# Will this change to a Trainium2 kernel pass its check?

The kernel runs 3 model parts in a row (gemma, jetmoe, whisper) on the 8 cores of one Trainium2 chip. It is written with Tile and Bass and kept as a source tree under src/, which a build step joins into one file. The check builds it, runs it in the instruction-level simulator with the race detector on, and compares the outputs with a reference. The source before the change passes.

## The change

~~~diff
--- a/src/common/exchange.py
+++ b/src/common/exchange.py
@@ -81,7 +81,7 @@
         self._sent()
         self.unread.append((lane, EVERY_PAIR, [src for _, src in every]))
         return Arrival(self, slot, EVERY_PAIR, [dst for dst, _ in every])
-    def root(self, place, src, landing, tracked=False, settle=False):
+    def root(self, place, src, landing, tracked=False):
         slot, lane, topology = self.arrivals.pop(0), None if tracked else self._lane(), self.net.topology
         self.unread_by_root += [] if tracked else [(lane, src)]
         for arm, rank in topology.arms(POOL):
@@ -93,9 +93,13 @@
             self.cc.remote_dma(
                 place(rank), src, remote_sem=slot, pid=root.pnc, routing_id=root.rid, dma_engine_mask=mask, **how
             )
-            for sent_on, source in self.unread_by_root if settle else ():
-                self.cc.wait_inc(sent_on, mask.bit_count(), acquire_for_writing=[source])
         self._sent()
+    def settle_root(self):
+        for arm, rank in self.net.topology.arms(POOL):
+            if rank:
+                count = self.net.topology.engines(arm, 0).bit_count()
+                for sent_on, source in self.unread_by_root:
+                    self.cc.wait_inc(sent_on, count, acquire_for_writing=[source])
     def _settle_oldest(self):
         lane, count, sources = self.unread.pop(0)
         self.cc.wait_inc(lane, count, acquire_for_writing=sources, block_collective=True)
--- a/src/jetmoe/combine.py
+++ b/src/jetmoe/combine.py
@@ -62,7 +62,7 @@
             return near[ts(rank % 2, OWN), rank // 2, :]
         return far[0][ts(rank - IN_SBUF[i], OWN), :]
     landing = [near[:], *(rows[:, :] for rows in far)]
-    k.ex.root(place, near[0:OWN, 0, :], landing, settle=i == len(BATCHES) - 1)
+    k.ex.root(place, near[0:OWN, 0, :], landing)
 def store(k, i):
     cols, n = batch_columns(i), IN_SBUF[i] * QOWN
     out = k.out[:, cols].rearrange("(b q) f -> b q f", b=TB)
--- a/src/jetmoe/order.py
+++ b/src/jetmoe/order.py
@@ -108,6 +108,8 @@
     sum_batch(k, LAST)
     collect(k, LAST)
 def end(k):
+    k.map.free("rows", "early", "arrive")
+def settle(k):
     k.ex.settle()
-    k.map.free("rows", "early", "send", "arrive")
+    k.ex.settle_root()
 
~~~

## Review

The diff moves the root waits on unread_by_root out of root() into settle_root, and drops "send" from the free in end. What do lines 80 to 115 of src/jetmoe/order.py do in fall_back, in the routed parts and in end?

~~~text
$ cat -n src/jetmoe/order.py | sed -n '80,115p'
80	def fall_back(k):
81	    with k.tc.If(k.overflows > 0, label="dense"):
82	        dense(k)
83	def gate_projection(k, *hand_over):
84	    place_experts(k)
85	    k.p = Pipeline(k)
86	    open_exchange(k, *hand_over)
87	    gate_section(k, k.p)
88	def up_projection(k):
89	    arrivals = shared_gather(k)
90	    place_routed(k)
91	    up_section(k, k.p)
92	    for arrival in arrivals:
93	        arrival.wait()
94	    place_send(k)
95	def rows(k):
96	    down_section(k, k.p)
97	    k.map.free("sg", "hs_all")
98	    shared_rows_exchange(k)
99	    k.arrivals = [send_rows(k, i) for i in range(LAST)]
100	def last_rows(k):
101	    last_rows_section(k, k.p)
102	    k.map.free(*(f"slot{i}" for i in range(RING)), "routed")
103	    k.arrivals.append(send_rows(k, LAST))
104	def collect_first(k):
105	    for i in range(LAST):
106	        collect(k, i)
107	def last_sums(k):
108	    sum_batch(k, LAST)
109	    collect(k, LAST)
110	def end(k):
111	    k.ex.settle()
112	    k.map.free("rows", "early", "send", "arrive")
~~~

Where over the whole of src/ do settle, end, unread_by_root and the root sends appear, so that the caller of the new settle function can be identified?

~~~text
$ grep -rnE 'settle|\bend\(|\bend\b|unread|\.root\(|order\.' src
src/jetmoe/down.py:74:def piece_slots(k, first, end):
src/jetmoe/down.py:75:    return k.ring.holding(2 * N_PIECES + first, 2 * N_PIECES + end)
src/jetmoe/order.py:110:def end(k):
src/jetmoe/order.py:111:    k.ex.settle()
src/jetmoe/plan.py:33:def add_slots(k, end):
src/jetmoe/plan.py:34:    for n in range(len(k.ring.slots), end):
src/jetmoe/loads.py:17:def load_ring(k, first, end, window=None):
src/jetmoe/loads.py:18:    k.stream.section(f"ring{first}", [k.ring.feed(first, k.pieces[first:end], window)])
src/jetmoe/combine.py:65:    k.ex.root(place, near[0:OWN, 0, :], landing, settle=i == len(BATCHES) - 1)
src/whisper/mlp.py:95:    k.ex.root(lambda rank: k.OUT[:, rank, :], k.yc[:], [k.OUT[:]], tracked=True)
src/whisper/order.py:95:    bg.settle()
src/whisper/order.py:101:    k.bg.settle()
src/whisper/order.py:105:    k.bg.settle()
src/whisper/order.py:144:    k.ex.settle()
src/schedule.py:7:from src.gemma.order_mlp import down_tile, end as end_gemma, first_units, last_share, other_units
src/schedule.py:12:    begin_start, collect_first, end, fall_back, first_part, fourth_part, gate_projection, gather, last_rows, last_sums,
src/schedule.py:23:def early_pieces(j, end):
src/schedule.py:25:    add_slots(j, end)
src/schedule.py:26:    load_ring(j, first, end, window=2)
src/schedule.py:107:    end(j)
src/gemma/order_mlp.py:36:    k.ex.settle()
src/gemma/order_mlp.py:74:        k.ex_hid.settle()
src/gemma/order_mlp.py:75:        k.ex.settle()
src/gemma/order_mlp.py:82:def end(k):
src/gemma/order_mlp.py:83:    k.ex_out.settle()
src/common/arena.py:27:        start, end, used = claim
src/common/arena.py:28:        assert start + used + size <= end, f"{layer} {region}: no room for {name}, {used} + {size} of {end - start}"
src/common/order.py:41:            self.settle()
src/common/order.py:45:    def settle(self):
src/common/ring.py:29:    def holding(self, first, end):
src/common/ring.py:30:        return [self.slots[i % self.count] for i in range(first, min(end, first + self.count))]
src/common/exchange.py:42:        self.unread = []
src/common/exchange.py:43:        self.unread_by_root = []
src/common/exchange.py:56:        while any(u[0] is lane for u in self.unread):
src/common/exchange.py:57:            self._settle_oldest()
src/common/exchange.py:63:            self.unread.append((lane, self.nc.gpsimd.remote_dma_broadcast_local_sem_inc, [src]))
src/common/exchange.py:82:        self.unread.append((lane, EVERY_PAIR, [src for _, src in every]))
src/common/exchange.py:84:    def root(self, place, src, landing, tracked=False, settle=False):
src/common/exchange.py:86:        self.unread_by_root += [] if tracked else [(lane, src)]
src/common/exchange.py:96:            for sent_on, source in self.unread_by_root if settle else ():
(52 lines in all)
~~~

In src/jetmoe/order.py end (lines 110 to 112) calls k.ex.settle and frees four regions; the grep shows end(j) at src/schedule.py line 107 and no caller of a bare settle. Does the import from src.jetmoe.order in lines 1 to 80 of src/schedule.py name settle?

~~~text
$ cat -n src/schedule.py | sed -n '1,80p'
1	from src.common.handover import in_place, to_everyone
2	from src.common.order import Warm, look_back
3	from src.gemma.config import NG, NT
4	from src.gemma.order_attention import attention_half
5	from src.gemma.down import output_columns, store as store_gemma
6	from src.gemma.plan import place_output
7	from src.gemma.order_mlp import down_tile, end as end_gemma, first_units, last_share, other_units
8	from src.jetmoe.combine import store, sum_batch
9	from src.jetmoe.config import D as D_JETMOE, EARLY, LAST, OWN, RING, TB, batch_columns
10	from src.jetmoe.loads import load_gates, load_ring, weight_pieces
11	from src.jetmoe.order import (
12	    begin_start, collect_first, end, fall_back, first_part, fourth_part, gate_projection, gather, last_rows, last_sums,
13	    last_tiles, load_counts, rows, second_part, shared_tile, third_part, turn_half, up_projection,
14	)
15	from src.jetmoe.plan import add_slots, place_gates, place_last_bank, place_ring
16	from src.whisper.config import D as D_WHISPER
17	from src.whisper.loads import load_first, load_second
18	from src.whisper.order import (
19	    background, before_x, cross_half, first_norm, first_residual, mlp_half as whisper_mlp, queries, self_attention,
20	    spread_vectors,
21	)
22	from src.whisper.plan import open_exchange, place_first, place_late, place_middle, place_small, place_x
23	def early_pieces(j, end):
24	    first = len(j.ring.slots)
25	    add_slots(j, end)
26	    load_ring(j, first, end, window=2)
27	def gemma(g, j):
28	    attention_half(g)
29	    place_gates(j)
30	    load_gates(j)
31	    first_units(g)
32	    other_units(g, 1)
33	    other_units(g, 2)
34	def gemma_to_jetmoe(g, j):
35	    place_output(g)
36	    j.x = in_place(g.out_all, D_JETMOE)
37	    j.pieces = weight_pieces(j.ins)
38	    place_ring(j)
39	    look_back(g.nc, [g.hid[NT - 1, NG - 1]])
40	    early_pieces(j, 3)
41	    down_tile(g, 0)
42	    first_part(j)
43	    early_pieces(j, EARLY)
44	    down_tile(g, 1)
45	    second_part(j)
46	    down_tile(g, 2)
47	    third_part(j)
48	    down_tile(g, 3, lambda: fourth_part(j))
49	    begin_start(j)
50	    turn_half(j, 0, 0)
51	    last_share(g)
52	    gather(j, 0)
53	    output_columns(g, 2)
54	    turn_half(j, 0, 1)
55	    gather(j, 1)
56	    turn_half(j, 1, 0)
57	    output_columns(g, 3)
58	    load_counts(j)
59	    place_last_bank(j)
60	    turn_half(j, 1, 1)
61	    shared_tile(j, 0)
62	    gather(j, 2)
63	    turn_half(j, 2, 0)
64	    shared_tile(j, 1)
65	    turn_half(j, 2, 1)
66	    end_gemma(g)
67	def jetmoe(g, j, w):
68	    store_gemma(g, range(NT - 1))
69	    look_back(g.nc, [g.out_all[NT - 1]])
70	    add_slots(j, RING)
71	    load_ring(j, EARLY, RING)
72	    store_gemma(g, [NT - 1])
73	    last_tiles(j)
74	    g.map.free("rows")
75	    j.map.free("hidden")
76	    fall_back(j)
77	    j.map.free("keep", "temp")
78	    place_x(w)
79	    gate_projection(j, w.x_landing)
80	    load_ring(j, RING, None)
~~~

Lines 1 to 80 of src/schedule.py show that the import from src.jetmoe.order (lines 11 to 14) does not name settle; the lines after end(j) were not shown. What runs from line 80 on, around end(j)?

~~~text
$ cat -n src/schedule.py | sed -n '80,150p'
80	    load_ring(j, RING, None)
81	    up_projection(j)
82	def jetmoe_to_whisper(j, w):
83	    def hand_on(k, i):
84	        cols = batch_columns(i)
85	        n = min(cols.stop, D_WHISPER) - cols.start
86	        if n > 0:
87	            to_everyone(k.ex, w.x_landing, slice(cols.start, cols.start + n), k.near[i][0:OWN:TB, 0, 0:n])
88	    rows(j)
89	    place_first(w)
90	    load_first(w)
91	    w.warm = Warm(w, j.warm.zeros)
92	    before_x(w)
93	    for i in range(LAST):
94	        sum_batch(j, i)
95	        hand_on(j, i)
96	    handed_on = j.last_sum
97	    last_rows(j)
98	    spread_vectors(w)
99	    place_middle(w)
100	    load_second(w, handed_on)
101	    open_exchange(w)
102	    collect_first(j)
103	    background(w)
104	def whisper(j, w):
105	    place_small(w)
106	    first_norm(w, lambda: last_sums(j))
107	    end(j)
108	    place_late(w)
109	    self_attention(w)
110	    first_residual(w)
111	    store(j, 0)
112	    queries(w)
113	    store(j, 1)
114	    store(j, 2)
115	    cross_half(w)
116	    whisper_mlp(w)
117	def run_program(g, j, w):
118	    gemma(g, j)
119	    gemma_to_jetmoe(g, j)
120	    jetmoe(g, j, w)
121	    jetmoe_to_whisper(j, w)
122	    whisper(j, w)
~~~

In src/schedule.py, whisper calls end(j) at line 107 and place_late at 108, and no line calls settle; the diff does not edit the file, so the new settle likely never runs. From what does _lane settle an old lane, in src/common/exchange.py?

~~~text
$ cat -n src/common/exchange.py | sed -n '1,80p'
1	import concourse.bass as bass
2	from concourse.kernels.custom_comms import collective
3	from src.common.topology import Topology
4	from src.common.types import ALL, ALU, POOL, as_ap
5	RING = 42
6	EVERY_PAIR = 16
7	def _dims(n):
8	    return " ".join("abcd"[:n])
9	def slots(n):
10	    return dict(repeat=f"R p {_dims(n)} -> S p R {_dims(n)}")
11	def stacked(n):
12	    return dict(repeat=f"R p {_dims(n)} -> S (R p) {_dims(n)}")
13	def dealt(n):
14	    return dict(rearrange=f"R (S p) {_dims(n)} -> S (R p) {_dims(n)}")
15	class Arrival:
16	    def __init__(self, block, slot, count, landing):
17	        self.block, self.slot, self.count, self.landing = block, slot, count, landing
18	    def wait(self):
19	        self.block.cc.wait_inc(self.slot, self.count, acquire=self.landing)
20	class Exchange:
21	    STREAMS = 4
22	    def __init__(self, tc):
23	        self.tc, self.nc = tc, tc.nc
24	        self.topology = Topology(tc)
25	        self.opened = 0
26	    def open(self, outs, sends, lanes, ledger=False):
27	        block = Block(self, f"stream{self.opened % self.STREAMS}", outs, sends, lanes, ledger, first=not self.opened)
28	        self.opened += 1
29	        return block
30	    def sum_to_owners(self, parts, mine):
31	        collective(self.tc, "ReduceScatter", ALU.add, ALL, ins=[parts], outs=[mine])
32	class Block:
33	    def __init__(self, net, stream, outs, sends, lanes, ledger, first):
34	        self.net, self.nc, self.ledger = net, net.nc, ledger
35	        n = RING if first else sends + lanes
36	        self.block = net.tc.collective(
37	            replica_groups=ALL, shared_outs=[as_ap(o) for o in outs], sems=n, stream=stream
38	        )
39	        self.cc = self.block.__enter__()
40	        slots = list(self.cc.sems)[n - sends - lanes :]
41	        self.arrivals, self.lanes = slots[:sends], slots[sends:]
42	        self.unread = []
43	        self.unread_by_root = []
44	    @property
45	    def last_send(self):
46	        return self.cc.last_trigger
47	    def _sent(self):
48	        if self.block is not None:
49	            self.block.__exit__(None, None, None)
50	            self.block = None
51	    def _lane(self):
52	        if self.ledger:
53	            return self.lanes[0]
54	        lane = self.lanes.pop(0)
55	        self.lanes.append(lane)
56	        while any(u[0] is lane for u in self.unread):
57	            self._settle_oldest()
58	        return lane
59	    def everyone(self, dst, src, tracked=False, **pattern):
60	        slot, how = self.arrivals.pop(0), {}
61	        if not tracked:
62	            lane = how["local_sem"] = self._lane()
63	            self.unread.append((lane, self.nc.gpsimd.remote_dma_broadcast_local_sem_inc, [src]))
64	        count = self.cc.remote_dma_broadcast_einops(dst, src, remote_sem=slot, **how, **pattern)
65	        self._sent()
66	        return Arrival(self, slot, count, [dst])
67	    def both(self, piece):
68	        return self.swap(lambda parity: [(flip, [piece(parity)]) for flip in (1, 0)])
69	    def swap(self, moves):
70	        slot, lane, topology = self.arrivals.pop(0), self._lane(), self.net.topology
71	        for arm, rank in topology.arms(POOL):
72	            chosen, transfers = moves(rank % 2), []
73	            for n, (flip, pieces) in enumerate(chosen):
74	                peer = topology.peer(arm, rank ^ flip).pa
75	                to = [([src], [bass.Dst(dst, rid=peer.rid, pnc=peer.pnc, write_sem=slot.sem)]) for dst, src in pieces]
76	                mask = topology.share(arm, rank ^ flip, n, len(chosen))
77	                copy = dict(pieces=to, alu_op=bass.HOSTGEN_ALU_COPY)
78	                transfers.append(bass.RemoteDMATransfer(dma_engine_mask=mask, **copy))
79	            self.cc.remote_dma_fused(transfers, local_sem=lane)
80	        every = [piece for parity in range(2) for _, pieces in moves(parity) for piece in pieces]
~~~

Untracked root sends append (lane, source) to unread_by_root at line 86 (from the diff), and _lane at lines 51 to 58 settles an old lane only from unread. How does the rest of the file wait in root and settle?

~~~text
$ cat -n src/common/exchange.py | sed -n '80,125p'
80	        every = [piece for parity in range(2) for _, pieces in moves(parity) for piece in pieces]
81	        self._sent()
82	        self.unread.append((lane, EVERY_PAIR, [src for _, src in every]))
83	        return Arrival(self, slot, EVERY_PAIR, [dst for dst, _ in every])
84	    def root(self, place, src, landing, tracked=False, settle=False):
85	        slot, lane, topology = self.arrivals.pop(0), None if tracked else self._lane(), self.net.topology
86	        self.unread_by_root += [] if tracked else [(lane, src)]
87	        for arm, rank in topology.arms(POOL):
88	            if not rank:
89	                self.cc.wait_inc(slot, topology.root_increments, acquire=landing)
90	                continue
91	            root, mask = topology.peer(arm, 0).pa, topology.engines(arm, 0)
92	            how = {} if tracked else {"local_sem": lane}
93	            self.cc.remote_dma(
94	                place(rank), src, remote_sem=slot, pid=root.pnc, routing_id=root.rid, dma_engine_mask=mask, **how
95	            )
96	            for sent_on, source in self.unread_by_root if settle else ():
97	                self.cc.wait_inc(sent_on, mask.bit_count(), acquire_for_writing=[source])
98	        self._sent()
99	    def _settle_oldest(self):
100	        lane, count, sources = self.unread.pop(0)
101	        self.cc.wait_inc(lane, count, acquire_for_writing=sources, block_collective=True)
102	    def release(self, tile):
103	        name = tile[:].tensor.name
104	        while any(src.tensor.name == name for u in self.unread for src in u[2]):
105	            self._settle_oldest()
106	    def settle(self):
107	        if self.ledger:
108	            total, sources = sum(u[1] for u in self.unread), [src for u in self.unread for src in u[2]]
109	            self.unread = [(self.lanes[0], total, sources)]
110	        while self.unread:
111	            self._settle_oldest()
~~~

Root waits stood at exchange.py lines 96 and 97 inside the last root block, settle drained unread at 106 to 111. The hazards are sources overwritten while unread, the unfreed send region and semaphore counts left. Which source tiles does the jetmoe exchange send from, in src/jetmoe/combine.py?

~~~text
$ cat -n src/jetmoe/combine.py | sed -n '1,80p'
1	from src.common.exchange import dealt
2	from src.common.handover import store_on_root
3	from src.common.matmul import copy, product, turn_out
4	from src.common.types import ACT, ALU, BF16, DVE, F32, P, SP, ts
5	from src.jetmoe.config import BATCHES, CAP, E, GROUPS, IN_SBUF, OWN, QOWN, SUM_BANKS, TB, WIN, batch_columns, in_batch
6	def owned_mask(k):
7	    k.mask_own = k.map.tile("route", "mask_own", [OWN, E], BF16)
8	    k.nc.vector.tensor_scalar(k.mask_own[:], k.gates_own[:], 0.0, None, ALU.not_equal)
9	def owned_products(k):
10	    for i, (lhsT, rhs) in enumerate(((k.own_before[:], k.total[:]), (k.lower[0:OWN, 0:OWN], k.mask_own[:]))):
11	        product(k.nc, k.route_ps[0:OWN, 32 + i * E : 32 + (i + 1) * E], lhsT, rhs)
12	def owned_positions(k):
13	    k.own_pos = k.map.tile("route", "own_pos", [OWN, 2, E], F32)
14	    copy(k.nc, DVE, k.own_pos[:].rearrange("m a e -> m (a e)"), k.route_ps[0:OWN, 32 : 32 + 2 * E])
15	def weigh_rows(k):
16	    nc, tile = k.nc, k.map.tile
17	    ext, loc, r1, weight = (tile("route", name, [OWN, E], F32) for name in ("ext", "loc", "r1", "weight"))
18	    nc.vector.tensor_scalar(ext[:], k.own_pos[:, 0, :], float(CAP - WIN), 0.0, ALU.subtract, ALU.max)
19	    nc.vector.tensor_tensor(loc[:], k.own_pos[:, 1, :], ext[:], ALU.add)
20	    nc.vector.scalar_tensor_tensor(r1[:], loc[:], 1.0, k.mask_own[:], ALU.add, ALU.mult)
21	    copy(nc, DVE, weight[:], k.gates_own[:])
22	    k.q = tile("route", "q", [OWN, 2, E, 16], BF16)
23	    index = k.iota1[0:OWN, 0:WIN].rearrange("p (u r) -> p u r", u=2)
24	    for e in range(E):
25	        nc.vector.tensor_scalar(
26	            k.q[:, :, e, :], index, r1[:, e : e + 1], weight[:, e : e + 1], ALU.is_equal, ALU.mult
27	        )
28	def weigh_turn(k):
29	    turn_out(k, "weigh", ACT, k.weigh[:], [k.q[:, u].rearrange("p e r -> p (e r)") for u in range(2)])
30	def send_rows(k, i):
31	    return k.ex.everyone(k.y_recv[i][:], k.y_send[i][:], tracked=i == 0, **dealt(2))
32	def sum_places(k, g):
33	    width, (_, at) = GROUPS[g][1] * P // len(SUM_BANKS[g]), in_batch(g)
34	    for n, (name, b) in enumerate(SUM_BANKS[g].items()):
35	        yield slice(at + n * width, at + (n + 1) * width), k.bank[b][0:OWN, 0:width], name
36	def start_sums(k, g):
37	    at = batch_columns(in_batch(g)[0]).start
38	    for cols, ob, _ in sum_places(k, g):
39	        sx = k.sx[:, at + cols.start : at + cols.stop]
40	        k.nc.tensor.matmul(ob, k.pair[:], sx, start=True, stop=False, skip_group_check=True)
41	def finish_sums(k, g):
42	    rows = k.y_recv[in_batch(g)[0]]
43	    for cols, ob, _ in sum_places(k, g):
44	        for u in range(2):
45	            k.nc.tensor.matmul(
46	                ob, k.weigh[:, u, :], rows[:, u, cols], start=False, stop=u == 1, skip_group_check=True
47	            )
48	def copy_sums(k, g):
49	    for cols, ob, name in sum_places(k, g):
50	        k.last_sum = copy(k.nc, DVE if name == "vector" else ACT, k.near[in_batch(g)[0]][0:OWN, 0, cols], ob)
51	def sum_batch(k, i):
52	    for g in BATCHES[i]:
53	        start_sums(k, g)
54	    k.arrivals[i].wait()
55	    for g in BATCHES[i]:
56	        finish_sums(k, g)
57	        copy_sums(k, g)
58	def collect(k, i):
59	    near, far = k.near[i], k.far[i]
60	    def place(rank):
61	        if rank < IN_SBUF[i]:
62	            return near[ts(rank % 2, OWN), rank // 2, :]
63	        return far[0][ts(rank - IN_SBUF[i], OWN), :]
64	    landing = [near[:], *(rows[:, :] for rows in far)]
65	    k.ex.root(place, near[0:OWN, 0, :], landing, settle=i == len(BATCHES) - 1)
66	def store(k, i):
67	    cols, n = batch_columns(i), IN_SBUF[i] * QOWN
68	    out = k.out[:, cols].rearrange("(b q) f -> b q f", b=TB)
69	    near = [(out[b, 0:n, :].rearrange("(a q) f -> q a f", q=2 * QOWN), k.near[i][b:P:TB, :, :]) for b in range(TB)]
70	    far = [(out[:, n:P, :], rows[:, :].rearrange("(q b) f -> b q f", b=TB)) for rows in k.far[i]]
71	    store_on_root(k, {SP: near + far})
~~~

Where does src/jetmoe/plan.py place the tiles that the exchange sends from and receives into?

~~~text
$ cat -n src/jetmoe/plan.py | sed -n '1,80p'
1	from src.common.arena import Space
2	from src.common.ring import Ring
3	from src.common.types import F32, I32, N_CORES, P
4	from src.jetmoe.config import (
5	    BATCHES, CAP, D, DSL, E, FSJ, FSL, IN_SBUF, ND, NF, N_BANKS, OWN, PIECE, RING, T, TB, batch_width,
6	)
7	def place_gates(k):
8	    k.gates = k.map.tile("gates", "gates", [P, TB, E])
9	    k.gT16 = k.map.tile("gates", "gT16", [P, ND])
10	def place_early(k):
11	    m: Space = k.map
12	    k.ws = m.tile("shared", "ws", [P, 2, ND, FSL])
13	    k.wsd = m.tile("shared", "wsd", [P, FSJ, DSL])
14	    k.gates_own = m.tile("early", "gates_own", [OWN, E])
15	    k.lower = m.tile("early", "lower", [P, P])
16	    k.iota1 = m.tile("early", "iota1", [P, CAP], F32)
17	    k.before = m.tile("early", "before", [P, E + 1])
18	    k.pair = m.tile("early", "pair", [P, OWN])
19	    k.is_mine = m.tile("early", "is_mine", [P, E], F32)
20	    k.total = m.tile("early", "total", [P, E])
21	    k.gT = m.tile("early", "gT", [P, ND], F32)
22	    k.pos1 = m.tile("early", "pos1", [P, TB, E], F32)
23	    k.pick = m.tile("early", "pick", [P, TB, CAP])
24	    k.starts = m.tile("early", "starts", [1, E + 1], I32)
25	    k.weigh = m.tile("early", "weigh", [P, 2, OWN])
26	    k.groups = m.tile("early", "groups", [P, N_CORES + 1])
27	    k.limit = m.tile("early", "limit", [N_CORES + 1, 1], F32)
28	    k.flag = m.tile("early", "flag", [1, 1], I32)
29	    k.ssq = m.tile("early", "ssq", [P, TB], F32)
30	    k.rstd = m.tile("early", "rstd", [P, TB], F32)
31	def place_ring(k):
32	    k.ring = Ring(k.sems, RING)
33	def add_slots(k, end):
34	    for n in range(len(k.ring.slots), end):
35	        k.ring.slots.append(k.map.tile(f"slot{n}", f"slot{n}", [P, PIECE]))
36	def place_start(k):
37	    m = k.map
38	    k.xT = m.tile("xT", "xT", [P, ND, T])
39	    k.sx = m.tile("rows", "sx", [P, D])
40	    k.hT = m.tile("rows", "hT", [P, ND, CAP])
41	    k.hsT = m.tile("rows", "hsT", [P, 2, T])
42	    k.s_send = m.tile("rows", "s_send", [P, TB, DSL])
43	    k.slot_rstd = m.tile("rows", "slot_rstd", [P, CAP], F32)
44	    k.hs_last = m.tile("rows", "hs_last", [P, FSL])
45	    k.sg_last = m.tile("rows", "sg_last", [P, FSL], F32)
46	    k.bank = [None, *(m.bank("all", [P, 512], turn=i) for i in range(1, N_BANKS))]
47	def place_last_bank(k):
48	    k.bank[0] = k.map.bank("all", [P, 512])
49	def place_experts(k):
50	    m = k.map
51	    k.hs_all = m.tile("hs_all", "hs_all", [P, FSJ, T])
52	    k.y_recv = [m.tile("arrive", f"y_recv{i}", [P, 2, batch_width(i)]) for i in range(len(BATCHES))]
53	    k.near, k.far = [], []
54	    for i, in_sbuf in enumerate(IN_SBUF):
55	        n, rows = batch_width(i), T - in_sbuf * OWN
56	        k.near.append(m.tile("near", f"near{i}", [P, in_sbuf // 2, n]))
57	        k.far.append([k.nc.dram_tensor(f"far{i}", [rows, n], k.near[i].dtype)] if rows else [])
58	    k.sg = m.tile("sg", "sg", [P, NF, CAP], F32)
59	def place_routed(k):
60	    k.map.free("xT")
61	    k.hid = k.map.tile("routed", "hid", [P, NF, CAP])
62	    k.yw = k.map.tile("routed", "yw", [P, ND, 2, N_CORES, 16])
63	def place_send(k):
64	    k.map.free("shared")
65	    k.y_send = [k.map.tile("send", f"y_send{i}", [P, 2, batch_width(i)]) for i in range(len(BATCHES))]
66	def open_exchange(k, *hand_over):
67	    landing = [k.hs_all, k.sx[0:OWN, :], *k.y_recv, *k.near, *(far for fars in k.far for far in fars), *hand_over]
68	    k.ex = k.net.open(landing, sends=3 + 2 * len(BATCHES) + len(hand_over) * 2, lanes=7)
~~~

How does src/common/arena.py decide that a region may be reused, and what does free do?

~~~text
$ cat -n src/common/arena.py | sed -n '1,80p'
1	from src.common.plan import BANKS, BANK_BYTES, N_BANKS, PLAN, SBUF_BYTES
2	from src.common.types import BF16, F32, I32
3	_BYTES = {BF16: 2, F32: 4, I32: 4}
4	_ALIGN = 32
5	def bytes_of(shape, dtype):
6	    size = _BYTES[dtype]
7	    for n in shape[1:]:
8	        size *= n
9	    return -(-size // _ALIGN) * _ALIGN
10	class Arena:
11	    def __init__(self, sbuf, psum):
12	        self.sbuf, self.psum = sbuf, psum
13	        self.claims = {}
14	        self.names = set()
15	        self.bank_tiles = 0
16	    def claim(self, layer, region):
17	        key = layer, region
18	        if key not in self.claims:
19	            start, size = PLAN[layer][region]
20	            assert start % _ALIGN == 0 and start + size <= SBUF_BYTES, key
21	            for other, (lo, hi, _) in self.claims.items():
22	                assert start + size <= lo or hi <= start, f"{key} lies on {other}, which is not free"
23	            self.claims[key] = [start, start + size, 0]
24	        return self.claims[key]
25	    def tile(self, layer, region, name, shape, dtype):
26	        claim, size = self.claim(layer, region), bytes_of(shape, dtype)
27	        start, end, used = claim
28	        assert start + used + size <= end, f"{layer} {region}: no room for {name}, {used} + {size} of {end - start}"
29	        assert (layer, name) not in self.names, f"two tiles of {layer} are named {name}"
30	        self.names.add((layer, name))
31	        claim[2] += size
32	        return self.sbuf.tile(list(shape), dtype, name=f"{layer}_{name}", offset=start + used)
33	    def bank(self, layer, bank, shape, dtype, name):
34	        assert 0 <= bank and bank + -(-bytes_of(shape, dtype) // BANK_BYTES) <= N_BANKS
35	        self.bank_tiles += 1
36	        return self.psum.tile(list(shape), dtype, name=f"{layer}_{name}_{self.bank_tiles}", offset=bank * BANK_BYTES)
37	class Space:
38	    def __init__(self, arena, layer):
39	        self.arena, self.layer = arena, layer
40	    def tile(self, region, name, shape, dtype=BF16):
41	        return self.arena.tile(self.layer, region, name, shape, dtype)
42	    def tiles(self, region, specs):
43	        return {name: self.tile(region, name, *spec) for name, *spec in specs}
44	    def free(self, *regions):
45	        for region in regions:
46	            del self.arena.claims[self.layer, region]
47	    def banks(self, what):
48	        return BANKS[self.layer][what]
49	    def bank(self, what, shape, dtype=F32, turn=0):
50	        bank = BANKS[self.layer].get(what, what)
51	        bank = bank[turn % len(bank)] if isinstance(bank, tuple) else bank
52	        return self.arena.bank(self.layer, bank, shape, dtype, what)
~~~

Arena.claim in src/common/arena.py line 22 asserts that a new region lies clear of every claimed one, and free (lines 44 to 46) only deletes a claim. What offsets does PLAN give the whisper regions and the jetmoe send region?

~~~text
$ cat -n src/common/plan.py | sed -n '1,80p'
1	SBUF_BYTES = 212_832
2	BANK_BYTES = 2048
3	N_BANKS = 8
4	def _stack(base, sizes):
5	    spans = {}
6	    for name, size in sizes.items():
7	        spans[name] = (base, size)
8	        base += size
9	    return spans
10	def _end(spans, name):
11	    return sum(spans[name])
12	_GEMMA = _stack(
13	    0,
14	    {
15	        "hid0": 18432,
16	        "hid1": 18432,
17	        "hid2": 18432,
18	        "hid3": 18432,
19	        "wo": 9216,
20	        "h2": 18432,
21	        "wr": 9216,
22	        "w0": 24576,
23	        "w1": 24576,
24	        "w2": 24576,
25	        "work": 22400,
26	        "keep": 4288,
27	        "gates": 256,
28	    },
29	)
30	_ALL = {"const": (_end(_GEMMA, "gates"), 1568)}
31	_GEMMA["w1_down"] = (_GEMMA["w1"][0], 8064)
32	_GEMMA["rows"] = (_GEMMA["w2"][0], 18432)
33	_GEMMA["mine"] = (_end(_GEMMA, "rows"), 4736)
34	def _slots(*places):
35	    spans = [(_GEMMA[name][0] + offset + 8192 * i, 8192) for name, offset, count in places for i in range(count)]
36	    return {f"slot{i}": span for i, span in enumerate(spans)}
37	_JETMOE = {
38	    **_slots(("w1", 8064, 2), ("wr", 0, 1), ("hid0", 0, 2), ("hid1", 0, 2), ("hid2", 0, 2), ("hid3", 0, 2)),
39	    "shared": (_GEMMA["work"][0], 16896),
40	    "early": (_GEMMA["work"][0] + 16896, 5504),
41	    "gates": _GEMMA["gates"],
42	    "route": (_GEMMA["h2"][0], 4512),
43	    "hidden": (_GEMMA["h2"][0], 3200),
44	    "zeros": (_GEMMA["wr"][0] + 8192, 1024),
45	    "hs_all": (_GEMMA["hid3"][0] + 16384, 11264),
46	    "arrive": (_GEMMA["h2"][0], 8192),
47	    "near": (_GEMMA["h2"][0] + 8192, 10240),
48	    "xT": (_GEMMA["w0"][0], 16384),
49	    "routed": (_GEMMA["w0"][0], 16384),
50	    "rows": (_GEMMA["w0"][0] + 16384, 16256),
51	    "sg": (_GEMMA["rows"][0], 14784),
52	    "temp": (_GEMMA["mine"][0], 3584),
53	    "keep": _GEMMA["keep"],
54	    "send": (_GEMMA["work"][0], 8192),
55	    "dense_a": (_GEMMA["hid3"][0] + 16384, 11264),
56	    "dense_b": (_GEMMA["rows"][0], 11264),
57	    "dense_w": (_GEMMA["h2"][0], 18432),
58	}
59	def _on(name, offset, size):
60	    return (_JETMOE[name][0] + offset, size)
61	_WHISPER = {
62	    "x": (_end(_JETMOE, "temp"), 2560),
63	    "load1": _on("sg", 0, 18432),
64	    "load2": _on("hs_all", 0, 11264),
65	    "load3": _on("shared", 8192, 8704),
66	    "keep": _on("keep", 0, 4288),
67	    "temp": _on("temp", 0, 3584),
68	    "w_mid": _on("slot5", 0, 18432),
69	    "w_up": _on("slot7", 0, 18432),
70	    "w_down": _on("slot3", 0, 18432),
71	    "memT": _on("slot9", 0, 16384),
72	    "kv": _on("routed", 0, 16384),
73	    "land": _on("slot0", 0, 16384),
74	    "small": _on("slot2", 0, 8192),
75	    "residual": _on("early", 0, 5504),
76	    "late1": _on("rows", 0, 12288),
77	    "residual2": _on("rows", 12288, 3968),
78	    "late2": _on("arrive", 0, 8192),
79	}
80	PLAN = {"all": _ALL, "gemma": _GEMMA, "jetmoe": _JETMOE, "whisper": _WHISPER}
~~~

PLAN puts send at the start of work with 8192 bytes; whisper load3 begins 8192 further and residual at 16896, late1 and late2 lie on rows and arrive. So the kept send claim meets no whisper region. Left is the count on the lanes. Does any library code, race detector or simulator part, judge a semaphore that is raised and never awaited, or a DMA still in flight at the end of the kernel?

~~~text
$ grep -rnE 'never waited|not waited|never awaited|in flight at|still in flight|outstanding|unwaited|local_sem.{0,80}(end|last wait)|at_finalize\(|checked = ' lib/concourse
(library or docs, not printed)
~~~

The grep points to lib/concourse/bass_interp.py line 5491, check_outstanding_dma, default True. What does that check require of a DMA whose semaphore nobody awaits?

~~~text
$ cat -n lib/concourse/bass_interp.py | sed -n '5466,5545p'
(library or docs, not printed)
~~~

check_program_end at bass_interp.py 5479 to 5492 asks the race detector, where there is one and check_outstanding_dma is set; its docstring says that it raises if the program ends with an increment from a DMA that no engine of that core waited for. The new code loses all waits on the jetmoe lanes, as src/schedule.py calls only end(j). The body of that check was not read.

## Verdict

1. The change moves k.ex.settle() and the root waits (exchange.py 96-97) into a new settle(k) in jetmoe/order.py. src/schedule.py is unchanged: it imports (lines 11-14) and calls (107) end, so settle likely never runs.
2. Memory: send stays claimed. PLAN puts it on the first 8192 bytes of work; whisper load3 begins 8192 and residual 16896 into it. late1, residual2 and late2 lie on rows and arrive. Arena.claim (arena.py 22) would assert on an overlap; none appears in the PLAN. So out of memory and a refused claim are closed.
3. Sources: y_send 1 and 2 and near are sent with local_sem (combine.py 31, 65). After the change neither region is freed, so no later tile lies there. Root sends land in other rows or columns of near, or in the DRAM tensor far (combine.py 60-63).
4. Weightiest: before, settle executed waits on the lanes and the wait_inc in root met the rest. Now nothing meets those increments, and bass_interp.py 5479-5492 raises at program end for a DMA increment that no engine awaited. Its message was not read; an increment not ordered with any wait is likely reported as a semaphore race.

Forecast: semaphore race.

## The check

~~~text
tile_stack_gemma_jetmoe_whisper_b.py: 50 modules, 3245 lines
E   concourse.bass_interp.WorkerRaceCondition: Worker process crashed during simulation: 2 (exit code 1), 4 (exit code 1), 5 (exit code 1), 6 (exit code 1), 7 (exit code 1), 8 (exit code 1)
E   Worker 2 raised bass_rust.SemaphoreRace: Pool (I-21946) clears semaphore 129:collective_3_88 from 32 to 0 but is not ordered after these increments of it, which may then land after it:
E     Pool (I-6729) (incremented it to 32)
E   (The other workers' errors are in this exception's `raised`, and on stderr.)
1 failed
~~~

## Finding the cause

Worker 2 reports SemaphoreRace, where Pool I-21946 clears semaphore 129, collective_3_88, from 32 to 0 while unordered after Pool I-6729, which raised it to 32. Which further races and other semaphores does check.log name?

~~~text
$ grep -rnE 'SemaphoreRace|clears semaphore|incremented it|\.py:[0-9]+.*(I-6729|I-21946)|I-6729|I-21946' check.log
29:bass_rust.SemaphoreRace: Pool (I-21946) clears semaphore 129:collective_3_88 from 32 to 0 but is not ordered after these increments of it, which may then land after it:
44:bass_rust.SemaphoreRace: Pool (I-21946) clears semaphore 129:collective_3_88 from 32 to 0 but is not ordered after these increments of it, which may then land after it:
59:bass_rust.SemaphoreRace: Pool (I-21946) clears semaphore 129:collective_3_88 from 32 to 0 but is not ordered after these increments of it, which may then land after it:
74:bass_rust.SemaphoreRace: Pool (I-21946) clears semaphore 129:collective_3_88 from 32 to 0 but is not ordered after these increments of it, which may then land after it:
89:bass_rust.SemaphoreRace: Pool (I-21946) clears semaphore 129:collective_3_88 from 32 to 0 but is not ordered after these increments of it, which may then land after it:
104:bass_rust.SemaphoreRace: Pool (I-21946) clears semaphore 129:collective_3_88 from 32 to 0 but is not ordered after these increments of it, which may then land after it:
120:E   Worker 2 raised bass_rust.SemaphoreRace: Pool (I-21946) clears semaphore 129:collective_3_88 from 32 to 0 but is not ordered after these increments of it, which may then land after it:
121:E     Pool (I-6729) (incremented it to 32)
~~~

check.log repeats one report, Pool I-21946 clearing collective_3_88 over the increment of I-6729; the grep did not show source lines. Do lines 1 to 60 of check.log name the source lines of these two instructions?

~~~text
$ cat -n check.log | sed -n '1,60p'
1	INFO:   [tile-sched] seeded slot tags at schedule_block entry: 417
2	INFO: coresim phase load the stock activation tables: 0.47s wall, 0.44s cpu in this process
3	INFO: coresim shared blob: 0.10GiB/core x 8 cores = 0.80GiB (poisoned at alloc) less 0.30GiB of inputs used in place; top mems: jetmoe_w_up=0.01GiB, jetmoe_w_gate=0.01GiB, jetmoe_w_down=0.01GiB, gemma_w_up=0.00GiB, gemma_w_gate=0.00GiB, gemma_w_down=0.00GiB, dense_part=0.00GiB, out_0=0.00GiB; the run needs 0.6GiB (extra 0.0GiB), 0.6GiB fits
4	INFO: coresim phase allocate and poison shared mems (162 mems): 0.21s wall, 1.32s cpu in this process
5	INFO: forking 8 workers one after another
6	Worker: 1, cores: [0]
7	Worker: 2, cores: [1]
8	Worker: 3, cores: [2]
9	Worker: 4, cores: [3]
10	Worker: 5, cores: [4]
11	Worker: 6, cores: [5]
12	Worker: 7, cores: [6]
13	Worker: 8, cores: [7]
14	INFO: coresim phase fork 8 workers: 0.17s wall, 0.16s cpu in this process
15	INFO: coresim phase copy 0.2 GB of inputs into 8 cores (0.3 GB used in place): 0.03s wall, 0.10s cpu in this process
16	Worker 8 failed:
29	bass_rust.SemaphoreRace: Pool (I-21946) clears semaphore 129:collective_3_88 from 32 to 0 but is not ordered after these increments of it, which may then land after it:
31	Worker 4 failed:
44	bass_rust.SemaphoreRace: Pool (I-21946) clears semaphore 129:collective_3_88 from 32 to 0 but is not ordered after these increments of it, which may then land after it:
46	Worker 7 failed:
59	bass_rust.SemaphoreRace: Pool (I-21946) clears semaphore 129:collective_3_88 from 32 to 0 but is not ordered after these increments of it, which may then land after it:
~~~

What do the later parts of src/whisper/order.py send and settle, so that a place for the jetmoe settling can be chosen?

~~~text
$ cat -n src/whisper/order.py | sed -n '75,150p'
75	    run = k.bg.run
76	    run("M0 own K20")
77	    k.res1 = residual(k, "residual", k.xb, 4, 0, "res1")
78	    o_projection(k, lambda: run("K21 T30"), lambda: run("T31"))
79	    k.stream.behind(k.middle[1], k.sums_sent)
80	def queries(k):
81	    bg = k.bg
82	    bg.run("norms K30")
83	    bg.run("T40 K31")
84	    fold_cq(k)
85	    bg.loads += k.late
86	    bg.run("T41 M2")
87	    spread_cq(k)
88	    bg.run("K40")
89	    swap_k(k, 0, 4)
90	    bg.run("T50 T51 K41")
91	    cross_q(k)
92	    bg.run("K50 K51 M4 v_bias", load=False)
93	    swap_cq(k)
94	    cross_q_tiles(k)
95	    bg.settle()
96	    swap_k(k, 4, 6)
97	    k.kv_banks = "kv_last"
98	    k.res2 = residual(k, "residual2", k.x1f, 5, 2, "res2", more=6)
99	def value(k, f, load=True):
100	    k.bg.run("V%d0 V%d1" % (f, f), load=load)
101	    k.bg.settle()
102	    swap_v(k, f, f + 1)
103	def scores(k):
104	    k.bg.run("V00 V01 V10 V11")
105	    k.bg.settle()
106	    swap_v(k, 0, 2)
107	    cross_scores(k, 0)
108	    cross_qc_tile(k)
109	    cross_softmax(k, 0)
110	    value(k, 2)
111	    cross_scores(k, 1)
112	    cross_softmax(k, 1)
113	    k.nc.scalar.preload_act_table_set("gelu_apprx_tanh_and_others")
114	    value(k, 3)
115	    value(k, 4, load=False)
116	    cross_norm(k, 0)
117	    value(k, 5, load=False)
118	def mix(k):
119	    for j, g in ((0, 0), (1, 0), (0, 1), (1, 1)):
120	        cross_transpose(k, j, g)
121	    k.warm(1, 6)
122	    cross_mix(k, [(g, f) for g in range(2) for f in range(4)] + [(0, 4), (1, 4)], first=True)
123	    cross_norm(k, 1)
124	    cross_spread(k)
125	    k.warm(1, 6)
126	    cross_mix(k, [(0, 5), (1, 5)], last=True)
127	    cross_out(k)
128	def second_residual(k):
129	    fold_up(k, (0, 1, 2))
130	    k.warm(7, 6)
131	    co_projection(k, lambda: k.warm(2, 3))
132	    fold_up(k, (3, 4))
133	    k.stream.behind(k.bg.loads, k.sums_sent)
134	    final_residual(k)
135	    k.warm(6, 6)
136	def cross_half(k):
137	    scores(k)
138	    mix(k)
139	    second_residual(k)
140	def mlp_half(k):
141	    mlp(k)
142	    down(k)
143	    exchange_partials(k)
144	    k.ex.settle()
145	    k.warm(6, 5)
146	    reduce_columns(k)
147	    gather_output(k)
148	    look_back(k.nc, [k.x_landing, *k.w_qkv, *k.w_ck, *k.mem[:4], k.w_oO, k.w_oC, k.rowsB, k.rowsO, k.b_up])
149	    look_back(k.nc, [*k.landing, k.hid, k.y3])
150	    store(k)
~~~

How does Topology.arms open the per-core arms, and can settle_root iterate it outside root, in src/common/topology.py?

~~~text
$ cat -n src/common/topology.py | sed -n '1,80p'
1	from concourse.libnrt import ArmIdentity
2	from concourse.replica_groups import get_dma_mask_from_physical
3	from src.common.types import N_CORES
4	N_ARMS = 128
5	class Topology:
6	    def __init__(self, tc):
7	        self.tc = tc
8	        cores = [ArmIdentity(i, n=N_ARMS) for i in range(N_ARMS)]
9	        self.by_logical = {core.logical: core for core in cores}
10	        (self.root_increments,) = {
11	            sum(self.engines(self.by_logical[chip + r], 0).bit_count() for r in range(1, N_CORES))
12	            for chip in range(0, N_ARMS, N_CORES)
13	        }
14	    def arms(self, *engines):
15	        for arm in self.tc.SwitchCoreId(list(engines), n=N_ARMS):
16	            yield arm, arm.logical % N_CORES
17	    def peer(self, arm, rank):
18	        return self.by_logical[arm.logical - arm.logical % N_CORES + rank]
19	    def engines(self, arm, rank):
20	        return get_dma_mask_from_physical(arm.pa.phys, self.peer(arm, rank).pa.phys)
21	    def share(self, arm, rank, part, parts):
22	        n = 16 // parts
23	        mask = ((1 << n) - 1) << (part * n)
24	        assert self.engines(arm, rank) & mask == mask, (arm.logical, rank, part)
25	        return mask
~~~

check.log gives no source line for I-6729 or I-21946. topology.py 14 to 16 lets settle_root open its own core switch, and whisper/order.py 144 settles the whisper exchange alone. A call of the new settle after store(j, 2), well behind the last root sends, should order the increments before the clear.

The message names semaphore collective_3_88, which Pool I-21946 clears from 32 to 0 without being ordered after the increment by Pool I-6729. It is likely the local_sem lane of an untracked send of the jetmoe exchange. The change took k.ex.settle() out of end in jetmoe/order.py and the wait_inc on the lanes of unread_by_root out of root in exchange.py, and put both under a new settle(k). src/schedule.py was left alone: lines 11 to 14 do not import settle and whisper calls end(j) at line 107, so neither Block.settle nor settle_root is reached for this exchange. Completion of such sends is left to the kernel, so with no wait on the lane the clear, likely at the kernel's end, is not ordered after the increment. The cure is the missing call.

~~~diff
--- a/src/schedule.py
+++ b/src/schedule.py
@@ -10,7 +10,7 @@
 from src.jetmoe.loads import load_gates, load_ring, weight_pieces
 from src.jetmoe.order import (
     begin_start, collect_first, end, fall_back, first_part, fourth_part, gate_projection, gather, last_rows, last_sums,
-    last_tiles, load_counts, rows, second_part, shared_tile, third_part, turn_half, up_projection,
+    last_tiles, load_counts, rows, second_part, settle, shared_tile, third_part, turn_half, up_projection,
 )
 from src.jetmoe.plan import add_slots, place_gates, place_last_bank, place_ring
 from src.whisper.config import D as D_WHISPER
@@ -112,6 +112,7 @@
     queries(w)
     store(j, 1)
     store(j, 2)
+    settle(j)
     cross_half(w)
     whisper_mlp(w)
 def run_program(g, j, w):
~~~

The check likely passes. The lanes of the broadcasts get Pool waits and those of the root sends get announced counts before the clear. No ring reset is likely in the way, since the version without these waits was built without a refusal.

~~~text
tile_stack_gemma_jetmoe_whisper_b.py: 50 modules, 3246 lines
Relative error of output 0 in the simulator: 7.878e-03
Relative error of output 1 in the simulator: 8.921e-03
Relative error of output 2 in the simulator: 1.002e-02
1 passed
~~~

The fix was run again with one part left out at a time (lines of the changed kernel):
- src/schedule.py:13: needed; without it: E   NameError: name 'settle' is not defined
- src/schedule.py:115: needed; without it: E   concourse.bass_interp.WorkerRaceCondition: Worker process crashed during simulation: 3 (exit code 1), 4 (exit code 1), 5 (exit code 1), 6 (exit code 1), 7 (exit code 1), 8 (exit code 1)

## Why

The change moved k.ex.settle() out of end in src/jetmoe/order.py and the root waits out of root in src/common/exchange.py into a new settle, which src/schedule.py never called. The jetmoe exchange thus lost both groups of waits on its local_sem lanes. The run stopped with SemaphoreRace: Pool I-21946 clears collective_3_88 from 32 to 0, not ordered after the increment by Pool I-6729. With settle imported and called after store(j, 2), the check passed; without that call, it failed with WorkerRaceCondition. The runs do not show which send I-6729 is, nor whether the broadcast waits or the root waits alone would have sufficed. In these runs, the jetmoe exchange held with its lane waits traced in the last root and end, or after store(j, 2), and failed with neither traced.

Read before the verdict: src/jetmoe/order.py:80-115, src/schedule.py:1-80, src/schedule.py:80-150, src/common/exchange.py:1-80, src/common/exchange.py:80-125, src/jetmoe/combine.py:1-80, src/jetmoe/plan.py:1-80, src/common/arena.py:1-80, src/common/plan.py:1-80, lib/concourse/bass_interp.py:5466-5545.
